# Will this change to a Trainium2 kernel pass its check?

The kernel runs 4 model parts in a row (aimv2, gmlpb, mamba370, rnnt) on the 8 cores of one Trainium2 chip. It is written with Tile and Bass and kept as a source tree under src/, which a build step joins into one file. The check builds it, runs it in the instruction-level simulator with the race detector on, and compares the outputs with a reference. The source before the change passes.

## The change

~~~diff
--- a/src/aimv2/attend.py
+++ b/src/aimv2/attend.py
@@ -54,10 +54,13 @@
         k, s, nc, b = self.k, self.s, self.k.nc, block(t)
         s.need(nc.tensor, f"C{t}_0", f"C{t}_1", "EV0", "EV1", "EV2")
         at = 128 * t - BLOCKS[b][0]
-        if at == 0:
+        if at == 0 and b < 2:
             s.take(nc.tensor, SUMS, f"PD{b}")
+            self.sums = k.bank[SUMS]
+        elif at == 0:
+            self.sums = self.take(f"P{t}", f"PD{b}")
         for r in range(TILES):
-            last = nc.tensor.matmul(k.bank[SUMS][:, at:at + 128], k["v"][:, r, :], k[f"pT{t % NT}"][:, r, :], start=r == 0, stop=r == TILES - 1)
+            last = nc.tensor.matmul(self.sums[:, at:at + 128], k["v"][:, r, :], k[f"pT{t % NT}"][:, r, :], start=r == 0, stop=r == TILES - 1)
         s.mark(f"P{t}", k.pe, last)
     def close(self, b):
         k, s, nc, (c0, n) = self.k, self.s, self.k.nc, BLOCKS[b]
@@ -84,7 +87,7 @@
         s.need(nc.vector, f"P{(BLOCKS[b][0] + BLOCKS[b][1]) // 128 - 1}", f"CN{b}")
         for blk, lo, cols, name, core, cores, off, w in CLASSES:
             if blk == b:
-                out, cells = k[name][:, core:core + cores, off:off + w], [t[:, lo:lo + cols] for t in (k.bank[SUMS], k["rb"])]
+                out, cells = k[name][:, core:core + cores, off:off + w], [t[:, lo:lo + cols] for t in (k.bank[SUMS] if b < 2 else self.sums, k["rb"])]
                 if w == A:
                     out, cells = out.rearrange("p c (i j) -> p c i j", i=STEPS), [t.rearrange("p (i c j) -> p c i j", i=STEPS, c=CORES) for t in cells]
                 else:
--- a/src/aimv2/attention.py
+++ b/src/aimv2/attention.py
@@ -8,16 +8,17 @@
 from src.common.lanes import Steps
 from src.common.pe import warm
 from src.common.section import behind, finished, section
-from src.gmlpb import offset
 from src.gmlpb.position import Turn, permute
 WEIGHTS = {1: "k", 2: "q", 3: "v"}
 FRONT = ("SQ0", "SQ1", "RT0", "SC0", "RT1", "T0", "SC1", "T1", "D0", "SQ2", "Wk", "D1", "RT2", "SC2", "k0a", "SQ3", "T2", "Wq", "RT3", "Ek0a",
          "D2", "q0a", "SC3", "SQ5", "T3", "Eq0a", "SQ4", "D3", "RT4", "SQ6", "SC4", "k0b", "SC5", "Ek0b", "T4", "SQ7", "q0b", "SQ8", "D4", "T5",
          "Eq0b", "RT6", "SC6", "D5", "SC7", "T6", "V0", "D6", "SQ9", "T7", "V1", "RT8", "D7", "SC8", "V2", "SC9", "T8", "D8", "V3", "T9", "k1", "D9",
          "Ek1", "EV0", "M0_0", "R0_0", "k2", "Ek2", "M0_1", "R0_1", "M0_2", "R0_2", "G0", "M1_0", "R1_0", "M1_1", "R1_1")
-BEHIND = {0: ("V4", "V5"), 1: ("V6", "V7", "EV1", "q1", "Eq1"), 2: ("V8", "V9", "EV2"), 5: ("CP0",), 6: ("q2", "Eq2"), 9: ("CP1",)}
-ACT_FIRST = {6: ("CN0",), 10: ("CN1",)}
-DVE_EARLY = {5: ("CL0",), 7: ("PD0",), 9: ("CL1",), 11: ("PD1",)}
+BEHIND = {0: ("q1",), 1: ("V4", "V5", "V6", "V7"), 2: ("V8", "V9"), 5: ("q2",), 6: ("CP0",), 10: ("CP1",)}
+ACT_FIRST = {7: ("CN0",)}
+ACT_AMONG = {1: ("Eq1",), 2: ("EV1",), 3: ("EV2",), 6: ("Eq2",)}
+DVE_EARLY = {7: ("PD0",)}
+DVE_LAST = {5: ("CL0",), 9: ("CL1",)}
 def frames():
     out = []
     for f in range(TILES + 1):
@@ -27,7 +28,7 @@
             out += [f"{step}{f}_{j}" for j in range(2) for step in "MR"]
         out += DVE_EARLY.get(f, ())
         if before:
-            out.append(f"X{f - 1}_0")
+            out += [f"X{f - 1}_0", *ACT_AMONG.get(f, ())]
         if last:
             out += [f"T{f - 2}_0", f"C{f - 2}_0", f"T{f - 2}_1"]
         if before:
@@ -36,10 +37,11 @@
             out.append(f"C{f - 2}_1")
         if here and f:
             out += [f"M{f}_2", f"R{f}_2", f"G{f}"]
+        out += DVE_LAST.get(f, ())
         if f >= 3:
             out.append(f"P{f - 3}")
         out += BEHIND.get(f, ())
-    return out + ["CL2", "T9_0", "C9_0", "T9_1", "C9_1", "PD1", "P8", "CP2", "CN2", "P9", "PD2"]
+    return out + ["CN1", "CL2", "T9_0", "C9_0", "T9_1", "C9_1", "PD1", "P8", "CP2", "CN2", "P9", "PD2"]
 def attention(k):
     nc = k.nc
     with section(k, "aimv2_attention"):
@@ -67,7 +69,7 @@
         heads.scale("v", w["v"], nc.gpsimd, k.pool)
         steps = {"SQ": norm.square, "RT": norm.root, "SC": norm.scale, "D": norm.drain, "V": heads.values, "EV": heads.values_out,
                  "M": attend.scores, "R": attend.reduce, "G": attend.gather, "X": attend.weights, "T": norm.turn, "C": attend.copy, "P": attend.product,
-                 "CL": attend.close, "CP": attend.spread, "CN": attend.spread_out, "PD": attend.place, "WS": lambda t: offset.row_sum(k, s, t)}
+                 "CL": attend.close, "CP": attend.spread, "CN": attend.spread_out, "PD": attend.place}
         def run(names):
             for name in names:
                 if name in ("Wk", "Wq"):
@@ -94,26 +96,22 @@
         run(frames())
         k.pe.hold(nc.sync)
         k.stream.issue("up4")
-        turn, banks = Turn(k), k.bank[0:5]
-        s.need(nc.tensor, "X9_2", "CN2")
+        turn, banks = Turn(k), [k.bank[b] for b in range(5) if b != attend.bank["P8"]]
+        s.need(nc.tensor, "X9_2", "C9_0")
         k.pool.hold(nc.tensor, permuted)
         vector_lane.hold(nc.tensor, rows)
-        spread = vectors.spread_out(k, banks[4], vectors.spread(k, banks[4]))
-        turn.tiles(banks[0:4], 4)
-        run([f"WS{t}" for t in (4, 5, 6, 7, 0, 1, 2, 3)])
+        spread = vectors.spread_out(k, k.bank[5], vectors.spread(k, k.bank[5]))
+        turn.tiles(banks, 4)
         s.need(nc.gpsimd, "V9", "q2")
         permute(k, range(4))
-        for h in range(2):
-            k.stream.release(f"wp{h}", k.pool, k.pool.n if h == 0 else permuted, also=[s.at[f"WS{4 * h + 3}"]])
-        k.stream.issue("gu5")
+        left = k.pool.n
         vector_lane.hold(nc.gpsimd, rows)
-        diagonal = offset.diagonal(k, s)
         turned = [turn.copy(nc.vector, k.dve) for _ in range(4)]
         k.act.hold(nc.tensor, spread)
-        s.need(nc.tensor, "PD1", "PD2")
+        s.need(nc.tensor, "PD1", "PD2", "CN2")
         columns = vectors.turn(k, k.bank[5:7])
         warm(k, k.bank[7], 5)
-        finished(k, ["wsum", "wdiag", "prow"], (k.pool, diagonal))
+        finished(k, ["wp0", "wp1", "prow"], (k.pool, left), (vector_lane, rows))
         finished(k, "wposT", turned[-1])
         finished(k, "send1a", s.at["PD1"])
         finished(k, "send1b", s.at["PD2"])
--- a/src/aimv2/dense.py
+++ b/src/aimv2/dense.py
@@ -3,6 +3,7 @@
 from src.aimv2.project import Own
 from src.common import vectors
 from src.common.dims import ACT, GELU, LN_EXP, SILU
+from src.common.lanes import Steps
 from src.common.section import behind as ending, finished, section
 from src.gmlpb import dense_in, offset
 from src.gmlpb.loads import constants
@@ -14,6 +15,12 @@
     nc = k.nc
     with section(k, "aimv2_dense"):
         own, turn = Own(k), Turn(k)
+        sums = Steps(k)
+        for h in (1, 0):
+            for c in range(4):
+                offset.row_sum(k, sums, 4 * h + c)
+            k.stream.release(f"wp{h}", *sums.at[f"WS{4 * h + 3}"])
+        diagonal = offset.diagonal(k, sums)
         k.stream.issue("wzv")
         rows = constants(k, k.io[0])
         own.last_sums()
@@ -54,6 +61,7 @@
         seconds = [k.bank[b] for b in (5, 7, 0)]
         dense_in.open_second(k, seconds)
         places = [k.bank[b] for b in (1, 2, 3, 6)]
+        k.pool.hold(nc.tensor, diagonal)
         counts += [offset.product(k, i, places[i]) for i in range(3)]
         ready = dense_in.norm_in(k, [(lambda i=i, p=p: first_out(k, 0, *p, counts[i]), p[1]) for i, p in enumerate(pieces)], k.bank[4])
         nc.scalar.preload_act_table_set(GELU)
~~~

## Review

The diff moves row sums WS and the wp0/wp1 releases from attention.py into dense.py, and picks four banks by attend.bank["P8"]. The first question is what attend.py does with bank, take, SUMS and the waits before each take, since the third block's sums now lie in a taken bank.

~~~text
$ cat -n src/aimv2/attend.py | sed -n '1,80p'
1	from src.aimv2.config import BLOCKS, CLASSES, TILES
2	from src.aimv2.plan import NP, NT
3	from src.aimv2.qkv import chunk
4	from src.common.dims import A, ACT, ALU, AX, BF16, CORES, STEPS
5	TURNED, SUMS = (5, 6), 7
6	HALVES = (0, 4, TILES)
7	def block(t):
8	    return next(b for b, (c0, n) in enumerate(BLOCKS) if c0 <= 128 * t < c0 + n)
9	class Attend:
10	    def __init__(self, k, s, banks):
11	        self.k, self.s, self.banks, self.turn, self.bank = k, s, banks, 0, {}
12	    def take(self, name, reader):
13	        b = self.bank[name] = self.banks[self.turn % len(self.banks)]
14	        self.turn += 1
15	        self.s.take(self.k.nc.tensor, b, reader)
16	        return self.k.bank[b]
17	    def scores(self, t, j):
18	        k, s, nc, (c0, n) = self.k, self.s, self.k.nc, BLOCKS[j]
19	        s.need(nc.tensor, chunk("q", t), *sorted({chunk("k", r) for r in range(c0 // 128, (c0 + n) // 128)}))
20	        bank = self.take(f"M{t}_{j}", f"X{t}_{j}")
21	        s.mark(f"M{t}_{j}", k.pe, nc.tensor.matmul(bank[:, 0:n], k["qT"][:, 128 * t:128 * t + 128], k["kT"][:, c0:c0 + n], start=True, stop=True))
22	    def reduce(self, t, j):
23	        k, s, n = self.k, self.s, BLOCKS[j][1]
24	        s.need(k.nc.vector, f"M{t}_{j}")
25	        s.mark(f"R{t}_{j}", k.dve, k.nc.vector.tensor_reduce(k["mx"][:, t, j:j + 1], k.bank[self.bank[f"M{t}_{j}"]][:, 0:n], AX.X, ALU.max, negate=True))
26	    def gather(self, t):
27	        k, s, mx = self.k, self.s, self.k["mx"]
28	        s.need(k.nc.vector, *[f"R{t}_{j}" for j in range(3)])
29	        s.mark(f"G{t}", k.dve, k.nc.vector.scalar_tensor_tensor(k["nm"][:, t:t + 1], mx[:, t, 0:1], mx[:, t, 1:2], mx[:, t, 2:3], ALU.min, ALU.min))
30	    def weights(self, t, j):
31	        k, s, nc, (c0, n) = self.k, self.s, self.k.nc, BLOCKS[j]
32	        s.need(nc.scalar, f"G{t}")
33	        if j == 0:
34	            s.take(nc.scalar, f"p{t % NP}", f"T{t}_1")
35	        src = k.bank[self.bank[f"M{t}_{j}"]][:, 0:n]
36	        s.mark(f"X{t}_{j}", k.act, nc.scalar.activation(k[f"p{t % NP}"][:, c0:c0 + n], src, ACT.Exp, bias=k["nm"][:, t:t + 1], accum_out=k["sums"][:, t, j:j + 1]))
37	    def turned(self, t, h):
38	        k, s, nc, bank = self.k, self.s, self.k.nc, TURNED[h]
39	        s.need(nc.tensor, f"X{t}_{2 * h}")
40	        s.take(nc.tensor, bank, f"C{t}_{h}")
41	        ps = k.bank[bank][:].bitcast(BF16)
42	        for i, r in enumerate(range(*HALVES[h:h + 2])):
43	            last = nc.tensor.transpose(ps[:, 128 * i:128 * i + 128], k[f"p{t % NP}"][:, 128 * r:128 * r + 128], k["ident"][:])
44	        s.mark(f"T{t}_{h}", k.pe, last)
45	    def copy(self, t, h):
46	        k, s, nc = self.k, self.s, self.k.nc
47	        engine, lane, copy = (nc.vector, k.dve, nc.vector.tensor_copy) if h else (nc.scalar, k.act, nc.scalar.copy)
48	        s.need(engine, f"T{t}_{h}")
49	        s.take(engine, f"pT{t % NT}_{h}", f"P{t}")
50	        lo, hi = HALVES[h:h + 2]
51	        src = k.bank[TURNED[h]][:].bitcast(BF16)[:, 0:128 * (hi - lo)].rearrange("p (r q) -> p r q", q=128)
52	        s.mark(f"C{t}_{h}", lane, copy(k[f"pT{t % NT}"][:, lo:hi, :], src))
53	    def product(self, t):
54	        k, s, nc, b = self.k, self.s, self.k.nc, block(t)
55	        s.need(nc.tensor, f"C{t}_0", f"C{t}_1", "EV0", "EV1", "EV2")
56	        at = 128 * t - BLOCKS[b][0]
57	        if at == 0:
58	            s.take(nc.tensor, SUMS, f"PD{b}")
59	        for r in range(TILES):
60	            last = nc.tensor.matmul(k.bank[SUMS][:, at:at + 128], k["v"][:, r, :], k[f"pT{t % NT}"][:, r, :], start=r == 0, stop=r == TILES - 1)
61	        s.mark(f"P{t}", k.pe, last)
62	    def close(self, b):
63	        k, s, nc, (c0, n) = self.k, self.s, self.k.nc, BLOCKS[b]
64	        t0, t1 = c0 // 128, (c0 + n) // 128
65	        s.need(nc.vector, *[f"X{t}_{j}" for t in range(t0, t1) for j in range(3)])
66	        k.dve.hold(nc.vector, k.dve(nc.vector.tensor_reduce(k["rinv"][:, t0:t1], k["sums"][:, t0:t1, 0:3], AX.X, ALU.add)))
67	        k.dve.hold(nc.vector, k.dve(nc.vector.reciprocal(k["rinv"][:, t0:t1], k["rinv"][:, t0:t1])))
68	        s.take(nc.vector, "diag", f"CP{b}")
69	        for t in range(t0, t1):
70	            last = nc.vector.tensor_scalar(k["diag"][:, t - t0, :], k["ident"][:], k["rinv"][:, t:t + 1], None, ALU.mult)
71	        s.mark(f"CL{b}", k.dve, last)
72	    def spread(self, b):
73	        k, s, cnt = self.k, self.s, BLOCKS[b][1] // 128
74	        s.need(k.nc.tensor, f"CL{b}")
75	        s.take(k.nc.tensor, TURNED[1], f"CN{b}")
76	        s.mark(f"CP{b}", k.pe, k.nc.tensor.matmul(k.bank[TURNED[1]][:, 0:128 * cnt], k["ones"][:], k["diag"][:, 0:cnt, :], start=True, stop=True))
77	    def spread_out(self, b):
78	        k, s, n = self.k, self.s, BLOCKS[b][1]
79	        s.need(k.nc.scalar, f"CP{b}")
80	        s.take(k.nc.scalar, "rb", f"PD{b}")
~~~

Lines 12-16 show take hands out the next bank of the ring and waits for its named last reader; spread takes bank TURNED[1], which is 6, at line 75, naming CN as its next reader, and writes it at line 76. What does attention.py build around the frames: the ring, the permute, the releases and the tail?

~~~text
$ cat -n src/aimv2/attention.py | sed -n '43,122p'
43	def attention(k):
44	    nc = k.nc
45	    with section(k, "aimv2_attention"):
46	        s = Steps(k)
47	        norm, attend = Norm(k, s), Attend(k, s, range(5))
48	        heads = Heads(k, s)
49	        nc.scalar.preload_act_table_set(LN_EXP)
50	        ready = consts.first(k)
51	        ga, w, own_lane, vector_lane = k.io[TILES], dict(zip("kqv", k.io[TILES + 1:TILES + 4])), k.io[TILES + 4], k.io[TILES + 5]
52	        for i in range(TILES):
53	            x_tile(k, i)
54	            if i == 0:
55	                gain(k, ga)
56	            if i in WEIGHTS:
57	                qkv_weight(k, WEIGHTS[i], w[WEIGHTS[i]])
58	        k.stream.issue("wo0")
59	        k.core = nc.sync.partition_id()
60	        k.stream.issue("gate4")
61	        k.pool.hold(nc.tensor, ready)
62	        k.pool.hold(nc.scalar, ready)
63	        k.pool.hold(nc.vector, ready)
64	        warm(k, k.bank[7], 8)
65	        ga.hold(nc.gpsimd)
66	        s.mark("ga", k.pool, nc.gpsimd.tensor_copy(k["ga"][:], k["garows"][:]))
67	        heads.scale("v", w["v"], nc.gpsimd, k.pool)
68	        steps = {"SQ": norm.square, "RT": norm.root, "SC": norm.scale, "D": norm.drain, "V": heads.values, "EV": heads.values_out,
69	                 "M": attend.scores, "R": attend.reduce, "G": attend.gather, "X": attend.weights, "T": norm.turn, "C": attend.copy, "P": attend.product,
70	                 "CL": attend.close, "CP": attend.spread, "CN": attend.spread_out, "PD": attend.place, "WS": lambda t: offset.row_sum(k, s, t)}
71	        def run(names):
72	            for name in names:
73	                if name in ("Wk", "Wq"):
74	                    heads.scale(name[1], w[name[1]], nc.vector, k.dve)
75	                elif name[0] in "kq":
76	                    heads.project(name)
77	                elif name[0:2] in ("Ek", "Eq"):
78	                    heads.project_out(name[1:])
79	                else:
80	                    kind = name.rstrip("0123456789_")
81	                    at = [int(n) for n in name[len(kind):].split("_")]
82	                    (attend.turned if kind == "T" and len(at) == 2 else steps[kind])(*at)
83	        pid = nc.gpsimd.partition_id()
84	        rows = vectors.load(k, vector_lane, pid)
85	        run(FRONT)
86	        s.need(nc.gpsimd, "SQ7")
87	        k.pool.hold(nc.gpsimd)
88	        consts.rest(k)
89	        k.pool.hold(nc.gpsimd)
90	        permute(k, range(4, 8))
91	        permuted = k.pool.n
92	        s.need(nc.gpsimd, "SC9")
93	        own = own_rows(k, own_lane, pid)
94	        run(frames())
95	        k.pe.hold(nc.sync)
96	        k.stream.issue("up4")
97	        turn, banks = Turn(k), k.bank[0:5]
98	        s.need(nc.tensor, "X9_2", "CN2")
99	        k.pool.hold(nc.tensor, permuted)
100	        vector_lane.hold(nc.tensor, rows)
101	        spread = vectors.spread_out(k, banks[4], vectors.spread(k, banks[4]))
102	        turn.tiles(banks[0:4], 4)
103	        run([f"WS{t}" for t in (4, 5, 6, 7, 0, 1, 2, 3)])
104	        s.need(nc.gpsimd, "V9", "q2")
105	        permute(k, range(4))
106	        for h in range(2):
107	            k.stream.release(f"wp{h}", k.pool, k.pool.n if h == 0 else permuted, also=[s.at[f"WS{4 * h + 3}"]])
108	        k.stream.issue("gu5")
109	        vector_lane.hold(nc.gpsimd, rows)
110	        diagonal = offset.diagonal(k, s)
111	        turned = [turn.copy(nc.vector, k.dve) for _ in range(4)]
112	        k.act.hold(nc.tensor, spread)
113	        s.need(nc.tensor, "PD1", "PD2")
114	        columns = vectors.turn(k, k.bank[5:7])
115	        warm(k, k.bank[7], 5)
116	        finished(k, ["wsum", "wdiag", "prow"], (k.pool, diagonal))
117	        finished(k, "wposT", turned[-1])
118	        finished(k, "send1a", s.at["PD1"])
119	        finished(k, "send1b", s.at["PD2"])
120	        finished(k, ["rows", "cols", "urows", "ucols"], (vector_lane, rows), (k.dve, columns))
121	        finished(k, ["brows", "blhs", "spread", "h0"], (vector_lane, rows), (k.act, spread))
122	        finished(k, ["xo_0", "xo_1"], (own_lane, own))
~~~

Line 98 used to wait on CN2 and now waits on C9_0, with bank 5 for the spread; gu5 is no longer issued at line 108. Where are wp0, wp1, wsum, wdiag, wposT, gu5, wzv and prow placed, issued and released across the tree?

~~~text
$ grep -rnE '"(wp0|wp1|wsum|wdiag|wposT|gu5|wzv|up4|gate4|prow)"|wp\{|wp[01]|wsum|wdiag' src
src/aimv2/dense.py:17:        k.stream.issue("wzv")
src/aimv2/dense.py:88:        finished(k, "wposT", turned)
src/aimv2/attention.py:60:        k.stream.issue("gate4")
src/aimv2/attention.py:96:        k.stream.issue("up4")
src/aimv2/attention.py:107:            k.stream.release(f"wp{h}", k.pool, k.pool.n if h == 0 else permuted, also=[s.at[f"WS{4 * h + 3}"]])
src/aimv2/attention.py:108:        k.stream.issue("gu5")
src/aimv2/attention.py:116:        finished(k, ["wsum", "wdiag", "prow"], (k.pool, diagonal))
src/aimv2/attention.py:117:        finished(k, "wposT", turned[-1])
src/aimv2/loads.py:13:FIRST += [("gu5", [128, 2, 8, 256], _two(2560, 256))]
src/aimv2/gate_up.py:13:    return "gu5", k["gu5"][:, which, :, 128 * (f - 20):128 * (f - 20) + 128]
src/aimv2/gate_up.py:30:                k.stream.release("gu5", k.pe, k.pe.n)
src/common/vectors.py:17:    "prow": (RECV + 8704, [128, 768], BF16),
src/common/vectors.py:50:    lane.dma(start(out=k["prow"][96:97, :], in_=ins["gmlpb_b_pos0"].rearrange("t o -> o t")))
src/gmlpb/plan.py:9:    "wposT": (W + 20480, [128, RUNS, T], BF16),
src/gmlpb/plan.py:11:    "wsum": (CONST + 4448, [ABC, CORES], F32),
src/gmlpb/plan.py:12:    "wdiag": (W + 62720, [ABC + 1, CORES, ABC], BF16),
src/gmlpb/offset.py:5:    nc, name = k.nc, f"wp{t // 4}"
src/gmlpb/offset.py:8:    s.mark(f"WS{t}", k.act, nc.scalar.activation(k["junk"][0:ABC, 0:768], k[name][:, t % 4, :], ACT.Copy, accum_out=k["wsum"][:, t:t + 1]))
src/gmlpb/offset.py:10:    g, d, copy = k.nc.gpsimd, k["wdiag"], k.nc.gpsimd.tensor_copy
src/gmlpb/offset.py:12:    g.tensor_tensor(d[0:ABC], k["ident"][0:ABC, 0:ABC].unsqueeze(1).to_broadcast([ABC, CORES, ABC]), k["wsum"][:].unsqueeze(2).to_broadcast([ABC, CORES, ABC]), ALU.mult)
src/gmlpb/offset.py:13:    out, src = d[ABC:ABC + 1], k["prow"][ABC:ABC + 1, :]
src/gmlpb/offset.py:20:        last = k.nc.tensor.matmul(bank[rows, 0:384], k["spread"][0:ABC + 1, B_S][:, cols], k["wdiag"][:, 4 * th:4 * th + 4, :], start=True, stop=True)
src/gmlpb/loads.py:23:POSITION = [(f"wp{h}", [ABC, 4, T], _w_pos(h)) for h in range(2)]
src/gmlpb/position.py:6:        name = f"wp{t // 4}"
src/gmlpb/position.py:29:        return lane, lane(copy(k["wposT"][:, :, ABC * t:ABC * t + ABC], ps))
src/gmlpb/spatial.py:13:        recv, wposT = k["recv2"], k["wposT"]
src/mamba370/weights.py:10:    name, src, n = ("wpg", k["wpg"], 260) if part == 2 else ("wzv", k["wzv"][:, part], 256)
src/mamba370/loads.py:13:W_IN = [("wzv", [128, 2, 8, 256], _zv), ("wpg", [128, 8, 260], _pg), ("wf", [128, 4, 772], None)]
~~~

The new code in dense.py calls offset.row_sum and offset.diagonal with a fresh Steps. What do these functions read, write and wait for, and which lanes do they return?

~~~text
$ cat -n src/gmlpb/offset.py | sed -n '1,75p'
1	from src.common.dims import A, AB, ABC, ACT, ALU, CORES
2	from src.common.vectors import B_S
3	from src.gmlpb.config import parts
4	def row_sum(k, s, t):
5	    nc, name = k.nc, f"wp{t // 4}"
6	    k.stream.ready(nc.scalar, name)
7	    s.take(nc.scalar, "junk", f"WS{t}")
8	    s.mark(f"WS{t}", k.act, nc.scalar.activation(k["junk"][0:ABC, 0:768], k[name][:, t % 4, :], ACT.Copy, accum_out=k["wsum"][:, t:t + 1]))
9	def diagonal(k, s):
10	    g, d, copy = k.nc.gpsimd, k["wdiag"], k.nc.gpsimd.tensor_copy
11	    s.need(g, "WS3", "WS7")
12	    g.tensor_tensor(d[0:ABC], k["ident"][0:ABC, 0:ABC].unsqueeze(1).to_broadcast([ABC, CORES, ABC]), k["wsum"][:].unsqueeze(2).to_broadcast([ABC, CORES, ABC]), ALU.mult)
13	    out, src = d[ABC:ABC + 1], k["prow"][ABC:ABC + 1, :]
14	    copy(out[:, :, 0:A].rearrange("o c (i j) -> o c i j", i=10), src[:, 0:480].rearrange("o (i c j) -> o c i j", i=10, c=CORES))
15	    copy(out[:, :, A:AB], src[:, 480:512].rearrange("o (c r) -> o c r", c=CORES))
16	    return k.pool(copy(out[:, :, AB:ABC], src[:, 512:768].rearrange("o (c r) -> o c r", c=CORES)))
17	def product(k, i, bank):
18	    q, th = divmod(i, 2)
19	    for rows, cols in parts(q):
20	        last = k.nc.tensor.matmul(bank[rows, 0:384], k["spread"][0:ABC + 1, B_S][:, cols], k["wdiag"][:, 4 * th:4 * th + 4, :], start=True, stop=True)
21	    return k.pe(last)
22	def product_out(k, i, bank, count, engine, lane):
23	    q, th = divmod(i, 2)
24	    k.pe.hold(engine, count)
25	    copy = engine.copy if engine is k.nc.scalar else engine.tensor_copy
26	    return lane, lane(copy(k["goff"][:, q, 384 * th:384 * th + 384], bank[:, 0:384]))
~~~

offset.row_sum writes junk and wsum on the scalar engine and diagonal reads prow on gpsimd; both now run in aimv2_dense. Where are junk, the W, CONST and RECV regions and other tiles on those bytes defined?

~~~text
$ grep -rnE '"junk"|RECV \+|RECV,|RECV =|RECV\b.*=|\(RECV|CONST \+|CONST =|\bW \+|\bW =|\bW,|^W\b' src
src/aimv2/norm.py:18:            s.take(nc.scalar, "junk", f"SQ{i}")
src/aimv2/norm.py:19:            s.mark(f"SQ{i}", k.act, nc.scalar.activation(k["junk"][:], xt[:], ACT.Square, scale=1 / 32, accum_out=out))
src/aimv2/plan.py:7:    "hT": (W, [128, 8, T], BF16),
src/aimv2/plan.py:8:    "wqkv": (W + 20480, [128, 3, 8, 128], BF16),
src/aimv2/plan.py:9:    "qT": (W + 26624, [128, T], BF16),
src/aimv2/plan.py:10:    "kT": (W + 29184, [128, T], BF16),
src/aimv2/plan.py:11:    "v": (W + 31744, [128, 10, 128], BF16),
src/aimv2/plan.py:12:    "garows": (W + 34400, [128, 8], BF16),
src/aimv2/plan.py:13:    "ga": (W + 34400 + 256, [128, 8], F32),
src/aimv2/plan.py:14:    "stats1": (W + 34688, [128, 2, 16], F32),
src/aimv2/plan.py:15:    "junk": (W + 34816, [128, DIM], BF16),
src/aimv2/plan.py:16:    "squares": (W + 31744, [128, DIM], BF16),
src/aimv2/plan.py:17:    **{f"xn{i}": (W + 36864 + 2048 * i, [128, DIM], BF16) for i in range(XN)},
src/aimv2/plan.py:18:    **{f"xt{i}": (W + 45056 + 2048 * i, [128, DIM], BF16) for i in range(TILES)},
src/aimv2/plan.py:19:    **{f"p{i}": (W + 36864 + 2560 * i, [128, T], BF16) for i in range(NP)},
src/aimv2/plan.py:20:    **{f"pT{i}": (W + 45056 + 2560 * i, [128, TILES, 128], BF16) for i in range(NT)},
src/aimv2/plan.py:21:    "diag": (W + 52736, [128, 4, 128], BF16),
src/aimv2/plan.py:22:    "rb": (W + 53760, [128, 512], F32),
src/aimv2/plan.py:23:    "send1a": (RECV + 14848, [128, 8, ABC], BF16),
src/aimv2/plan.py:25:    "mx": (CONST + 5216, [128, 10, 4], F32),
src/aimv2/plan.py:26:    "nm": (CONST + 5376, [128, 10], F32),
src/aimv2/plan.py:27:    "rinv": (CONST + 5440, [128, 10], F32),
src/aimv2/plan.py:28:    "sums": (CONST + 4480, [128, 10, 4], F32),
src/aimv2/plan.py:29:    "recv1a": (RECV, [128, 8, ABC], BF16),
src/aimv2/plan.py:30:    "recv1b": (RECV + 1536, [128, 8, D], BF16),
src/aimv2/plan.py:31:    "x1_0": (W, [ABC, DIM], F32),
src/aimv2/plan.py:32:    "x1_1": (W + 4096, [128, 512], F32),
src/aimv2/plan.py:33:    "h2_0": (W + 6144, [ABC, DIM], BF16),
src/aimv2/plan.py:34:    "h2_1": (W + 8192, [128, 512], BF16),
src/aimv2/plan.py:35:    "h2T": (W + 9216, [128, 8, OWN], BF16),
src/aimv2/plan.py:36:    "y0_0": (W + 12352, [ABC, DIM], BF16),
src/aimv2/plan.py:37:    "y0_1": (W + 14400, [128, 512], BF16),
src/aimv2/plan.py:38:    "stats2": (W + 15424, [128, 16], F32),
src/aimv2/plan.py:39:    "hid": (W + 32768, [128, 22, OWN], BF16),
src/aimv2/plan.py:40:    "sg0": (W + 39808, [128, 3, OWN], BF16),
src/aimv2/plan.py:41:    "sg1": (W + 40768, [128, 3, OWN], BF16),
src/aimv2/plan.py:42:    "x1p": (W + 39808, [ABC, 512], F32),
src/aimv2/plan.py:43:    "dth": (W + 6144, [128, 5, D], BF16),
src/aimv2/plan.py:44:    "dpart": (W + 39808, [128, 5, D], F32),
src/aimv2/plan.py:45:    "xo_0": (W + 59136, [ABC, DIM], BF16),
(143 lines in all)
~~~

The same offset lines call s.need, s.take and s.mark and k.stream.ready, and section frames both functions. Where are finished, section, release, issue, ready and the Steps class defined?

~~~text
$ grep -rnE '^class |def (finished|section|release|issue|ready|need|take|mark|behind|hold|own|last_sums|constants|warm)\b' src/common
src/common/section.py:3:def section(k, name):
src/common/section.py:18:def finished(k, names, *at):
src/common/section.py:25:def behind(k):
src/common/kit.py:4:class Banks:
src/common/kit.py:13:class Kit:
src/common/arena.py:12:class Arena:
src/common/stream.py:4:class Stream:
src/common/stream.py:15:    def take(self, engine):
src/common/stream.py:25:    def issue(self, upto):
src/common/stream.py:34:    def ready(self, engine, *names):
src/common/stream.py:38:    def release(self, name, lane, count, last=True, also=()):
src/common/lanes.py:1:class Lane:
src/common/lanes.py:12:    def hold(self, engine, count=None):
src/common/lanes.py:17:class Ring:
src/common/lanes.py:21:    def take(self, *engines):
src/common/lanes.py:30:class Steps:
src/common/lanes.py:33:    def need(self, engine, *names):
src/common/lanes.py:37:    def mark(self, name, lane, inst):
src/common/lanes.py:39:    def take(self, engine, buffer, reader):
src/common/pe.py:18:class Feed:
src/common/pe.py:23:    def take(self, n=1):
src/common/pe.py:37:def warm(k, bank, n, columns=512):
~~~

Those lines place junk at W + 34816 inside hid, which runs from W + 32768, and end at xo_0, W + 59136; the earlier grep has wdiag at W + 62720. The Stream methods take, issue, ready and release begin in src/common/stream.py at lines 15, 25, 34 and 38. What do issue, ready and release do, and does issue of wzv cover gu5?

~~~text
$ cat -n src/common/stream.py | sed -n '1,60p'
1	from src.common.arena import RING, SLOT, SLOTS
2	from src.common.lanes import Lane
3	from src.common.section import finished
4	class Stream:
5	    def __init__(self, k, loads, slots):
6	        self.k, self.loads, self.next = k, loads, 0
7	        self.lane = [Lane(k.tc, f"slot{s}") for s in range(SLOTS + 1)]
8	        self.slot = {load[0]: s for load, s in zip(loads, slots, strict=True)}
9	        self.holder, self.freed = {}, set()
10	        self.credit, self.arrival = {}, {}
11	        k.lanes += self.lane
12	        k.loose |= set(self.lane)
13	    def restart(self):
14	        self.credit, self.arrival = {}, {}
15	    def take(self, engine):
16	        name, shape, _ = self.loads[self.next]
17	        s = self.slot[name]
18	        old = self.holder.get(s)
19	        assert old is None or old in self.freed, f"{name} would overwrite {old}, which is still in use"
20	        for lane, count in self.credit.pop(s, ()):
21	            lane.hold(engine, count)
22	        self.holder[s] = name
23	        self.next += 1
24	        return self.k.place(name, RING + SLOT * s, shape)
25	    def issue(self, upto):
26	        k = self.k
27	        while upto not in self.holder.values() or self.holder[self.slot[upto]] != upto:
28	            name, _, parts = self.loads[self.next]
29	            t, lane = self.take(k.nc.sync), self.lane[self.slot[name]]
30	            for where, src in parts(k):
31	                lane.dma(k.nc.sync.dma_start(out=t[where], in_=src))
32	            self.arrival[name] = lane.n
33	            finished(k, name, (lane, lane.n))
34	    def ready(self, engine, *names):
35	        for name in names:
36	            if name in self.arrival:
37	                self.lane[self.slot[name]].hold(engine, self.arrival[name])
38	    def release(self, name, lane, count, last=True, also=()):
39	        s = self.slot[name]
40	        arrived = [(self.lane[s], self.arrival[name])] if name in self.arrival else []
41	        finished(self.k, name, *arrived, (lane, count), *also)
42	        if last:
43	            self.credit[s] = ((lane, count), *also)
44	            self.freed.add(name)
~~~

The diff calls the row sums and the two releases before issue of wzv in src/aimv2/dense.py. Which work follows them on scalar, gpsimd, vector and tensor, and which lines read wdiag or wait for the sums?

~~~text
$ cat -n src/aimv2/dense.py | sed -n '1,80p'
1	from src.aimv2 import gate_up
2	from src.aimv2.down import first_out, first_sums
3	from src.aimv2.project import Own
4	from src.common import vectors
5	from src.common.dims import ACT, GELU, LN_EXP, SILU
6	from src.common.section import behind as ending, finished, section
7	from src.gmlpb import dense_in, offset
8	from src.gmlpb.loads import constants
9	from src.gmlpb.position import Turn
10	from src.mamba370 import weights
11	EARLY = 3
12	ISSUE = {1: "down01", 2: "win1", 4: "win2", 5: "down10"}
13	def dense(k):
14	    nc = k.nc
15	    with section(k, "aimv2_dense"):
16	        own, turn = Own(k), Turn(k)
17	        k.stream.issue("wzv")
18	        rows = constants(k, k.io[0])
19	        own.last_sums()
20	        own.sums(0)
21	        own.last_root()
22	        c = own.sums(1)
23	        k.pe.hold(nc.sync, c)
24	        k.stream.issue("wpg")
25	        ready = [own.last_turn(k.bank[6])]
26	        own.root()
27	        turn.tiles(k.bank[4:6], 0)
28	        for lane, c in ready:
29	            lane.hold(nc.tensor, c)
30	        gate_up.ahead(k, 0, (k.bank[0], k.bank[1]))
31	        ready += own.turn((k.bank[7], k.bank[6]))
32	        gate_up.ahead(k, 1, (k.bank[2], k.bank[3]))
33	        k.stream.take(nc.vector)
34	        nc.scalar.preload_act_table_set(SILU)
35	        for _ in range(2):
36	            copied = turn.copy(nc.scalar, k.act)
37	        def behind(g):
38	            if g in ISSUE:
39	                k.stream.issue(ISSUE[g])
40	            if g == 1:
41	                weights.halves(k)
42	            if 2 <= g <= 4:
43	                weights.fold(k, g - 2)
44	        ready = gate_up.gate_up(k, ready, behind)
45	        nc.scalar.preload_act_table_set(LN_EXP)
46	        k.act(nc.scalar.activation(k["hf"][:], k["spread"][:, vectors.A_LOG], ACT.Exp))
47	        copied[0].hold(nc.tensor, copied[1])
48	        k.dve.hold(nc.tensor, ready[-2])
49	        weights.tap_diagonals(k)
50	        pieces = [(k.bank[6], slice(0, 384)), (k.bank[4], slice(384, 512))]
51	        counts = [first_sums(k, 0, bank, cols=cols, late=(gate_up.GROUPS[-1][0], ready[-1])) for bank, cols in pieces]
52	        k.io[0].hold(nc.tensor, rows)
53	        k.io[0].hold(nc.vector, rows)
54	        seconds = [k.bank[b] for b in (5, 7, 0)]
55	        dense_in.open_second(k, seconds)
56	        places = [k.bank[b] for b in (1, 2, 3, 6)]
57	        counts += [offset.product(k, i, places[i]) for i in range(3)]
58	        ready = dense_in.norm_in(k, [(lambda i=i, p=p: first_out(k, 0, *p, counts[i]), p[1]) for i, p in enumerate(pieces)], k.bank[4])
59	        nc.scalar.preload_act_table_set(GELU)
60	        k.dve.hold(nc.tensor, ready - 4)
61	        counts.append(offset.product(k, 3, places[3]))
62	        engines = ((nc.scalar, k.act), (nc.vector, k.dve))
63	        added = [offset.product_out(k, i, places[i], counts[2 + i], *engines[i % 2]) for i in range(4)]
64	        finished(k, "goff", *added[2:])
65	        done = dense_in.second_half(k, ready, seconds)
66	        nc.scalar.preload_act_table_set(LN_EXP)
67	        c = dense_in.norm_second(k, done)
68	        ready = dense_in.rstd_second(k, c)
69	        send = dense_in.scale_second(k, ready)
70	        finished(k, "gvn", (k.dve, send))
71	        nc.scalar.preload_act_table_set(GELU)
72	        banks = [k.bank[b] for b in (3, 1, 2)]
73	        for lane, c in added:
74	            lane.hold(nc.tensor, c)
75	        counts = dense_in.first_half(k, banks)
76	        k.act.hold(nc.tensor, done[1])
77	        turn.tiles(seconds[0:2], 2)
78	        pairs = (k.bank[6], k.bank[4]), seconds[0:2]
79	        sums = gate_up.later(k, 0, pairs[0])
80	        k.pe.hold(nc.sync, sums[1])
~~~

The grep over src/common pointed to the Lane and Steps classes in src/common/lanes.py. What exactly do need, take, mark and hold do with a fresh Steps, with an unmarked reader, and with an iterable unpacked into the release?

~~~text
$ cat -n src/common/lanes.py | sed -n '1,50p'
1	class Lane:
2	    def __init__(self, tc, name):
3	        self.sem, self.n, self.seen = tc.alloc_semaphore(name), 0, {}
4	    def restart(self):
5	        self.n, self.seen = 0, {}
6	    def __call__(self, inst, by=1):
7	        inst.then_inc(self.sem, by)
8	        self.n += by
9	        return self.n
10	    def dma(self, inst):
11	        return self(inst, 16)
12	    def hold(self, engine, count=None):
13	        count = self.n if count is None else count
14	        if count > self.seen.get(engine.engine, 0):
15	            engine.wait_ge(self.sem, count)
16	            self.seen[engine.engine] = count
17	class Ring:
18	    def __init__(self, items):
19	        self.items, self.turn = list(items), -1
20	        self.credit = [None] * len(self.items)
21	    def take(self, *engines):
22	        self.turn += 1
23	        credit = self.credit[self.turn % len(self.items)]
24	        for lane, count in credit or ():
25	            for engine in engines:
26	                lane.hold(engine, count)
27	        return self.items[self.turn % len(self.items)]
28	    def give(self, *credit):
29	        self.credit[self.turn % len(self.items)] = credit
30	class Steps:
31	    def __init__(self, k):
32	        self.k, self.at, self.reader = k, {}, {}
33	    def need(self, engine, *names):
34	        for name in names:
35	            lane, count = self.at[name]
36	            lane.hold(engine, count)
37	    def mark(self, name, lane, inst):
38	        self.at[name] = (lane, lane(inst))
39	    def take(self, engine, buffer, reader):
40	        if buffer in self.reader:
41	            self.need(engine, self.reader[buffer])
42	        self.reader[buffer] = reader
~~~

Lines 38 to 44 of stream.py and 22 of the new dense.py leave the credit of wp0 and wp1 on the row sum alone, without the pool count of the permute. Open: the permute read, junk inside hid, prow. What does src/common/section.py do at a section boundary and in finished?

~~~text
$ cat -n src/common/section.py | sed -n '1,45p'
1	from contextlib import contextmanager
2	@contextmanager
3	def section(k, name):
4	    for lane in k.lanes:
5	        lane.restart()
6	    k.stream.restart()
7	    k.used, k.early, done = {}, {}, {}
8	    with k.tc.tile_critical(name=name, done=done):
9	        yield
10	        ends = [(lane, lane.n) for lane in k.lanes if lane.n and lane not in k.loose]
11	        for tensor_name, tensor in k.used.items():
12	            for lane, count in k.early.get(tensor_name, ends):
13	                done.setdefault((lane.sem, count), []).append(tensor[:])
14	        for lane in k.lanes:
15	            if lane.n:
16	                done.setdefault((lane.sem, lane.n), [])
17	    k.used = None
18	def finished(k, names, *at):
19	    last = {}
20	    for lane, count in at:
21	        last[lane] = max(count, last.get(lane, 0))
22	    at = tuple(last.items())
23	    for n in [names] if isinstance(names, str) else names:
24	        k.early[n] = at
25	def behind(k):
26	    t = k["scrap"]
27	    k.dve(k.nc.vector.memset(t[0:1, 0:1], 0.0))
28	    k.act(k.nc.scalar.copy(t[32:33, 0:1], k["eps"][32:33, :]))
29	    if k.pool.n:
30	        k.pool.hold(k.nc.gpsimd)
31	        k.pool(k.nc.gpsimd.memset(t[64:65, 0:1], 0.0))
~~~

The Kit class in src/common/kit.py hands out k[name], and k.place fills the stream slots. How does it give the junk, wsum and wp tiles in the second section, and what guards shared bytes such as junk and hid?

~~~text
$ cat -n src/common/kit.py | sed -n '1,70p'
1	from src.common.arena import Arena
2	from src.common.dims import BF16
3	from src.common.lanes import Lane
4	class Banks:
5	    def __init__(self, k):
6	        self.k = k
7	    def __getitem__(self, b):
8	        if isinstance(b, slice):
9	            return [self[i] for i in range(8)[b]]
10	        if self.k.used is not None:
11	            self.k.used[f"bank{b}"] = self.k.arena.bank[b]
12	        return self.k.arena.bank[b]
13	class Kit:
14	    def __init__(self, tc, ins, outs, plans):
15	        self.tc, self.nc = tc, tc.nc
16	        self.ins, self.outs = {n: t[:] for n, t in ins.items()}, [o[:] for o in outs]
17	        self.arena = Arena(tc.nc)
18	        self.bank = Banks(self)
19	        self.plan = {n: p for plan in plans for n, p in plan.items()}
20	        self.kept, self.used = {}, None
21	        self.core = None
22	        self.pe, self.act, self.dve, self.pool = self.engine_lanes = [Lane(tc, n) for n in ("pe", "act", "dve", "pool")]
23	        self.io = [Lane(tc, f"io{i}") for i in range(16)]
24	        self.lanes = [*self.engine_lanes, *self.io]
25	        self.loose = set(self.io)
26	    def place(self, name, offset, shape, dtype=BF16):
27	        t = self.kept[name] = self.arena.place(name, offset, shape, dtype)
28	        if self.used is not None:
29	            self.used[name] = t
30	        return t
31	    def __getitem__(self, name):
32	        if name not in self.kept:
33	            return self.place(name, *self.plan[name])
34	        if self.used is not None:
35	            self.used[name] = self.kept[name]
36	        return self.kept[name]
~~~

section.py lines 8 to 16 hand a done count for each used tile, and the diff gives wp0 and wp1 the pool count after both permutes. Lines 19 to 36 of kit.py give k[name] no wait. Open: which tiles lie on the bytes of junk, wsum, prow and wdiag, now written or read in aimv2_dense, and what does the permute read?

~~~text
$ grep -rnE 'CONST \+ (3[5-9]|4[0-4])[0-9]{2}|RECV \+ ([4-9][0-9]{3}|10[0-9]{3}),|W \+ 3[0-6][0-9]{3}|W \+ 6[0-4][0-9]{3}|def constants|k\[name\]\[|def permute|wp\{t' src
src/aimv2/down.py:44:    finished(k, name, (k.dve, k.dve(k.nc.vector.tensor_tensor(k[name][:], bank[:], k["x1_1"][:], ALU.add))))
src/aimv2/plan.py:11:    "v": (W + 31744, [128, 10, 128], BF16),
src/aimv2/plan.py:12:    "garows": (W + 34400, [128, 8], BF16),
src/aimv2/plan.py:13:    "ga": (W + 34400 + 256, [128, 8], F32),
src/aimv2/plan.py:14:    "stats1": (W + 34688, [128, 2, 16], F32),
src/aimv2/plan.py:15:    "junk": (W + 34816, [128, DIM], BF16),
src/aimv2/plan.py:16:    "squares": (W + 31744, [128, DIM], BF16),
src/aimv2/plan.py:17:    **{f"xn{i}": (W + 36864 + 2048 * i, [128, DIM], BF16) for i in range(XN)},
src/aimv2/plan.py:19:    **{f"p{i}": (W + 36864 + 2560 * i, [128, T], BF16) for i in range(NP)},
src/aimv2/plan.py:28:    "sums": (CONST + 4480, [128, 10, 4], F32),
src/aimv2/plan.py:39:    "hid": (W + 32768, [128, 22, OWN], BF16),
src/aimv2/plan.py:46:    "xo_1": (W + 61184, [128, 512], BF16),
src/aimv2/attend.py:87:                out, cells = k[name][:, core:core + cores, off:off + w], [t[:, lo:lo + cols] for t in (k.bank[SUMS], k["rb"])]
src/aimv2/gate_up.py:12:        return name, k[name][:, :, 128 * (f % 4):128 * (f % 4) + 128]
src/common/consts.py:15:    k.nc.gpsimd.memset(k[name][:], value)
src/common/consts.py:17:    t, g = k[name][:], k.nc.gpsimd
src/common/consts.py:25:    t, g = k[name][:], k.nc.gpsimd
src/common/vectors.py:12:    "urows": (CONST + 4032, [14, 128], BF16),
src/common/vectors.py:13:    "ucols": (CONST + 4384, [128, 14], F32),
src/common/vectors.py:14:    "brows": (RECV + 10240, [65, 202], BF16),
src/common/vectors.py:15:    "blhs": (RECV + 10752, [65, 128], BF16),
src/common/vectors.py:17:    "prow": (RECV + 8704, [128, 768], BF16),
src/common/vectors.py:18:    "hf": (CONST + 4352, [128, 4], F32),
src/common/vectors.py:28:        c = k.pool(nc.gpsimd.memset(k[name][at, cols], 0.0))
src/gmlpb/dense_in.py:34:            last = nc.tensor.matmul(ps[0:ABC, :], k["ghT"][:, kt, :], k[name][:, kt, c0:c0 + n], start=False, stop=kt == 3)
src/gmlpb/dense_in.py:57:                    last = nc.tensor.matmul(banks[g][lo:lo + n, ABC * i:ABC * i + ABC], k[name][:, kt, c0:c0 + n], k["ghT"][:, kt, :], start=kt == 0, stop=kt == 3)
src/gmlpb/plan.py:11:    "wsum": (CONST + 4448, [ABC, CORES], F32),
src/gmlpb/plan.py:12:    "wdiag": (W + 62720, [ABC + 1, CORES, ABC], BF16),
src/gmlpb/plan.py:22:    "uT": (W + 62112, [128, TILES, ABC], BF16),
src/gmlpb/plan.py:24:    "recv3_0": (RECV + 5632, [128, CORES, ABC], BF16),
src/gmlpb/plan.py:25:    "recv3_1": (RECV + 7168, [128, CORES, ABC], BF16),
src/gmlpb/offset.py:5:    nc, name = k.nc, f"wp{t // 4}"
src/gmlpb/offset.py:8:    s.mark(f"WS{t}", k.act, nc.scalar.activation(k["junk"][0:ABC, 0:768], k[name][:, t % 4, :], ACT.Copy, accum_out=k["wsum"][:, t:t + 1]))
src/gmlpb/loads.py:26:def constants(k, lane):
src/gmlpb/position.py:3:def permute(k, tiles):
src/gmlpb/position.py:6:        name = f"wp{t // 4}"
src/gmlpb/position.py:8:        src, out = k[name][:, t % 4, :], k[f"wpp{t}"][:].rearrange("p q (c t) -> p q c t", t=RUN)
src/mamba370/plan.py:11:    "mstats": (W + 64896, [128, 8], F32),
src/mamba370/plan.py:12:    "recv4": (RECV + 8704, [128, CORES, 4, AB], BF16),
src/mamba370/plan.py:18:    "parts": (CONST + 3744, [128, 4, 12], BF16),
(48 lines in all)
~~~

The grep showed wsum, prow and wdiag without an evident rival in the early part of aimv2_dense, and junk inside hid. It did not print where wpp0 to wpp7 lie, and the lines that write hid in gate_up.py were not read. Which outcome does the check give?

## Verdict

1. The change moves the row sums, wp0 and wp1 releases and wdiag into aimv2_dense, reorders frames, and puts block 2 products in a ring bank.
2. Block 2 sums: take (attend.py:12-16) waits for the ring bank's last reader. The turn excludes that bank; the other four have X readers, and X9_2 is awaited.
3. Bank 5 for the spread: C9_0 is its last copy (attend.py:47-52) and is awaited. Bank 6: CN2 and PD1 are awaited before vectors.turn. Bank 7: PD1 precedes warm.
4. wp0 and wp1: the new credit names only the row sum. The permute ended in the section before, and finished gives both tiles the pool count left. The loads that reuse their slots likely wait for it, since section.py:8-16 hands these counts to Tile.
5. gu5 is no longer issued in attention. Stream.issue (stream.py:25-33) loads in order up to wzv, likely including gu5, after both releases. Its wait is on scalar work that opens the section, so no cycle is seen.
6. wdiag: diagonal needs WS3 and WS7; the new pool hold precedes offset.product. Its prow bytes meet recv4 of a later layer.
7. junk (W + 34816) lies inside hid (W + 32768). Scalar writes junk first; hid likely follows SILU on scalar. This weighs most and is open, as gate_up.py writers were not read.
8. Open too: places of wpp tiles, the destination of constants, and exact frame order. None looks wrong, so a pass is likely.

Forecast: passes.

## The check

~~~text
tile_stack_aimv2_gmlpb_mamba370_rnnt.py: 51 modules, 2275 lines
Relative error of output 0 in the simulator: 3.613e-03
Relative error of output 1 in the simulator: 5.555e-03
Relative error of output 2 in the simulator: 7.398e-03
Relative error of output 3 in the simulator: 8.639e-03
1 passed
~~~

## What the pass rests on

The check passed with all four outputs compared. The choice of four banks without that of P8 looks the likeliest pillar, since PD2 reads P8's bank late. What does Turn.tiles write to the banks it is given, what does it wait for, and where do wpp tiles come from?

~~~text
$ cat -n src/gmlpb/position.py | sed -n '1,35p'
1	from src.common.dims import ABC, BF16
2	from src.gmlpb.config import RUN, RUNS
3	def permute(k, tiles):
4	    g, copy = k.nc.gpsimd, k.nc.gpsimd.tensor_copy
5	    for t in tiles:
6	        name = f"wp{t // 4}"
7	        k.stream.ready(g, name)
8	        src, out = k[name][:, t % 4, :], k[f"wpp{t}"][:].rearrange("p q (c t) -> p q c t", t=RUN)
9	        last = src[:, 512:768].rearrange("p (c r) -> p c r", c=8)
10	        copy(out[:, :, :, 0:10], src[:, 0:480].rearrange("p (i c j) -> p j c i", i=10, c=8))
11	        copy(out[:, 0:4, :, 10], src[:, 480:512].rearrange("p (c r) -> p r c", c=8))
12	        copy(out[:, 4:6, :, 10], last[:, :, 0:2].rearrange("p c r -> p r c"))
13	        k.pool(copy(out[:, :, :, 11:16], last[:, :, 2:32].rearrange("p c (t q) -> p q c t", q=RUNS)))
14	class Turn:
15	    def __init__(self, k):
16	        self.k, self.open = k, []
17	    def tiles(self, banks, first):
18	        k = self.k
19	        for t, bank in enumerate(banks, first):
20	            ps = bank[:].bitcast(BF16)[:, 0:RUNS * ABC].rearrange("p (q t) -> p q t", q=RUNS)
21	            for q in range(RUNS):
22	                last = k.nc.tensor.transpose(ps[:, q], k[f"wpp{t}"][:, q, :], k["ident"][0:ABC, 0:ABC])
23	            self.open.append((t, ps, k.pe(last)))
24	    def copy(self, engine, lane):
25	        k = self.k
26	        t, ps, count = self.open.pop(0)
27	        k.pe.hold(engine, count)
28	        copy = engine.copy if engine is k.nc.scalar else engine.tensor_copy
29	        return lane, lane(copy(k["wposT"][:, :, ABC * t:ABC * t + ABC], ps))
~~~

The bank P8 receives depends on how many takes precede it in the ring of range(5) set at attention.py line 49. Which lines in src/aimv2/project.py take banks from this ring?

~~~text
$ grep -rnE '\.take\(|Heads\(|\.turn\b|self\.bank|k\.bank' src/aimv2/project.py
14:                last = nc.tensor.matmul(k.bank[2][D * n:D * n + D, :], k["recv1b"][:, h, :], k[f"wo{h // 4}"][:, h % 4, 512 * n:512 * n + 512], start=h == 0, stop=h == 7)
16:        k.dve.hold(nc.scalar, k.dve(nc.vector.tensor_tensor(k["x1_1"][:], k.bank[2][:], k["xo_1"][:], ALU.add)))
21:            last = nc.tensor.matmul(k.bank[n][0:ABC, :], k["recv1a"][:, h, :], k[f"wo{h // 4}"][:, h % 4, cols], start=h == 0, stop=h == 7)
24:        k.dve.hold(nc.scalar, k.dve(nc.vector.tensor_tensor(k["x1_0"][:, cols], k.bank[n][0:ABC, :], k["xo_0"][:, cols], ALU.add)))
33:        c = k.pe(nc.tensor.matmul(k.bank[3][:, 0:1], k["fold"][:], st[:, 4:5], start=True, stop=True))
34:        k.act.hold(nc.vector, rstd(k, st[:, 5:6], k.bank[3][:, 0:1], [(k.pe, c)]))
~~~

The diff shows parts of frames(). What is the full body of frames() in the changed attention.py?

~~~text
$ cat -n src/aimv2/attention.py | sed -n '12,50p'
12	WEIGHTS = {1: "k", 2: "q", 3: "v"}
13	FRONT = ("SQ0", "SQ1", "RT0", "SC0", "RT1", "T0", "SC1", "T1", "D0", "SQ2", "Wk", "D1", "RT2", "SC2", "k0a", "SQ3", "T2", "Wq", "RT3", "Ek0a",
14	         "D2", "q0a", "SC3", "SQ5", "T3", "Eq0a", "SQ4", "D3", "RT4", "SQ6", "SC4", "k0b", "SC5", "Ek0b", "T4", "SQ7", "q0b", "SQ8", "D4", "T5",
15	         "Eq0b", "RT6", "SC6", "D5", "SC7", "T6", "V0", "D6", "SQ9", "T7", "V1", "RT8", "D7", "SC8", "V2", "SC9", "T8", "D8", "V3", "T9", "k1", "D9",
16	         "Ek1", "EV0", "M0_0", "R0_0", "k2", "Ek2", "M0_1", "R0_1", "M0_2", "R0_2", "G0", "M1_0", "R1_0", "M1_1", "R1_1")
17	BEHIND = {0: ("q1",), 1: ("V4", "V5", "V6", "V7"), 2: ("V8", "V9"), 5: ("q2",), 6: ("CP0",), 10: ("CP1",)}
18	ACT_FIRST = {7: ("CN0",)}
19	ACT_AMONG = {1: ("Eq1",), 2: ("EV1",), 3: ("EV2",), 6: ("Eq2",)}
20	DVE_EARLY = {7: ("PD0",)}
21	DVE_LAST = {5: ("CL0",), 9: ("CL1",)}
22	def frames():
23	    out = []
24	    for f in range(TILES + 1):
25	        here, before, last = f < TILES, f >= 1, f >= 2
26	        out += ACT_FIRST.get(f, ())
27	        if here and f > 1:
28	            out += [f"{step}{f}_{j}" for j in range(2) for step in "MR"]
29	        out += DVE_EARLY.get(f, ())
30	        if before:
31	            out += [f"X{f - 1}_0", *ACT_AMONG.get(f, ())]
32	        if last:
33	            out += [f"T{f - 2}_0", f"C{f - 2}_0", f"T{f - 2}_1"]
34	        if before:
35	            out += [f"X{f - 1}_1", f"X{f - 1}_2"]
36	        if last:
37	            out.append(f"C{f - 2}_1")
38	        if here and f:
39	            out += [f"M{f}_2", f"R{f}_2", f"G{f}"]
40	        out += DVE_LAST.get(f, ())
41	        if f >= 3:
42	            out.append(f"P{f - 3}")
43	        out += BEHIND.get(f, ())
44	    return out + ["CN1", "CL2", "T9_0", "C9_0", "T9_1", "C9_1", "PD1", "P8", "CP2", "CN2", "P9", "PD2"]
45	def attention(k):
46	    nc = k.nc
47	    with section(k, "aimv2_attention"):
48	        s = Steps(k)
49	        norm, attend = Norm(k, s), Attend(k, s, range(5))
50	        heads = Heads(k, s)
~~~

Attend.take is called in attend.py for the thirty scores and then P8, over range(5), so P8 gets turn 30 (10 tiles by 3 blocks), which is bank 30 mod 5 = 0. Lines 18 to 23 of position.py write the banks with no wait of their own. Does the exclusion of P8's bank carry the safety?

The list of turn banks in attention.py leaves out attend.bank["P8"], which is bank 0. It keeps the wpp4 transposes off the bank where P8 and P9 hold the block 2 sums until PD2 on vector has read them. The tensor engine waits for X9_2, C9_0, the permute and the rows, and for PD2 only after turn.tiles. With banks 0 to 3, the first transposes write bank 0 while PD2 may still read it, as nothing orders the two. The race detector should report a write and a read of bank 0.

~~~diff
--- a/src/aimv2/attention.py
+++ b/src/aimv2/attention.py
@@ -96,7 +96,7 @@
         run(frames())
         k.pe.hold(nc.sync)
         k.stream.issue("up4")
-        turn, banks = Turn(k), [k.bank[b] for b in range(5) if b != attend.bank["P8"]]
+        turn, banks = Turn(k), k.bank[0:4]
         s.need(nc.tensor, "X9_2", "C9_0")
         k.pool.hold(nc.tensor, permuted)
         vector_lane.hold(nc.tensor, rows)
~~~

The build should go through and the simulator should stop with PsumBankConflict in aimv2_attention: the tensor engine's transposes into PSUM bank 0 against the vector engine's reads of it in PD2.

~~~text
tile_stack_aimv2_gmlpb_mamba370_rnnt.py: 51 modules, 2275 lines
E   concourse.bass_interp.WorkerRaceCondition: Worker process crashed during simulation: 1 (exit code 1), 2 (exit code 1), 3 (exit code 1), 4 (exit code 1), 5 (exit code 1), 6 (exit code 1), 7 (exit code 1), 8 (exit code 1)
E   Worker 1 raised bass_rust.PsumBankConflict: PSUM bank conflict (core 0): DVE READ(bank0) and the earlier PE WRITE(bank0) both use PSUM bank 0, partitions 0-31, and nothing orders them: the earlier instruction is PE instruction #472 and engine DVE is only synchronized with PE instructions through #465. Two engines may not access one 2048-byte PSUM bank within the same 32-partition quadrant at the same time, reads included and whether or not their bytes overlap (here partitions 0-127 on PE and 0-127 on DVE): the bank is one single-ported RAM per partition and the hardware does not arbitrate. On trn2 the NEFF runs to completion and NRT reports TRAINIUM_NC_ERROR_TYPE_PSUM_COLLISION (NRT_EXEC_COMPLETED_WITH_ERR, code 1004), a colliding read can return corrupted data and a colliding Activation or DVE write is mostly dropped; measured for every pairing of a PE write, an Activation read or write and a DVE read or write in one block, clean across quadrants and across banks. Order the two with a semaphore wait, or put them on different banks. (neuron-cc's scheduler fences such pairs, in a 
E   Prior Instruction I-1243 :  PE Matmult out=[dt.bfloat16@bank0_set+480:[[1024, 128], [1, 96]]] in=[dt.bfloat16@timed_kernel/ident_101_set:[[128, 96], [1, 96]], dt.bfloat16@timed_kernel/wpp4_610_set+640:[[768, 96], [1, 128]]] start_tensor_calc=True stop_tensor_calc=True is_transpose=True tile_size=(128, 128) tile_position=(0, 0)  update:S[pe]++1 layer=timed_kernel
E   Current Instruction I-1226 : DVE TensorTensor wait:S[act]>=77 out=[dt.bfloat16@timed_kernel/send1b_1195_set+256:[[512, 128], [1, 256]]] in=[dt.float32@bank0_set:[[512, 128], [1, 256]], dt.float32@timed_kernel/rb_970_set:[[512, 128], [1, 256]]] op=AluOpType.mult  update:S[dve]++1 layer=timed_kernel
E   Prior WRITE AP: PhysicalAccessPattern(ap=[[1024, 128], [1, 96]], offset=480, dtype=dt.bfloat16, dynamic_ap_info=None, memref='bank0', memsetref='bank0_set', shape_register=None, bass_ap=None)
E   Current READ AP: PhysicalAccessPattern(ap=[[512, 128], [1, 256]], offset=0, dtype=dt.float32, dynamic_ap_info=None, memref='bank0', memsetref='bank0_set', shape_register=None, bass_ap=None)
E   Prior Instruction Traceback:
E     File "test_sim_stack_aimv2_gmlpb_mamba370_rnnt.py", line 1161, in test_tile_stack_aimv2_gmlpb_mamba370_rnnt
E       _rtest()
E     File "test_sim_stack_aimv2_gmlpb_mamba370_rnnt.py", line 867, in test_tile_stack_aimv2_gmlpb_mamba370_rnnt
E       _ret = tile_stack_aimv2_gmlpb_mamba370_rnnt_kernel(tc, ins, outs)
E     File "src/main.py:26, in tile_stack_aimv2_gmlpb_mamba370_rnnt_kernel
E       schedule__run(k)
E     File "src/schedule.py:25, in schedule__run
E       aimv2_attention__attention(k)
E     File "src/aimv2/attention.py:104, in aimv2_attention__attention
E       turn.tiles(banks, 4)
E     File "src/gmlpb/position.py:22, in tiles
E       last = k.nc.tensor.transpose(ps[:, q], k[f"wpp{t}"][:, q, :], k["ident"][0:common_dims__ABC, 0:common_dims__ABC])
E   Current Instruction Traceback:
E     File "test_sim_stack_aimv2_gmlpb_mamba370_rnnt.py", line 1161, in test_tile_stack_aimv2_gmlpb_mamba370_rnnt
E       _rtest()
E     File "test_sim_stack_aimv2_gmlpb_mamba370_rnnt.py", line 867, in test_tile_stack_aimv2_gmlpb_mamba370_rnnt
E       _ret = tile_stack_aimv2_gmlpb_mamba370_rnnt_kernel(tc, ins, outs)
E     File "src/main.py:26, in tile_stack_aimv2_gmlpb_mamba370_rnnt_kernel
E       schedule__run(k)
E     File "src/schedule.py:25, in schedule__run
E       aimv2_attention__attention(k)
E     File "src/aimv2/attention.py:96, in aimv2_attention__attention
E       run(aimv2_attention__frames())
E     File "src/aimv2/attention.py:84, in run
E       (attend.turned if kind == "T" and len(at) == 2 else steps[kind])(*at)
E     File "src/aimv2/attend.py:95, in place
E       last = nc.vector.tensor_tensor(out, *cells, common_dims__ALU.mult)
E   (The other workers' errors are in this exception's `raised`, and on stderr.)
1 failed
~~~

## Why

In src/aimv2/attention.py the list of banks for turn.tiles leaves out attend.bank["P8"], which is bank 0, where P8 and P9 put the block 2 sums that PD2 reads on the vector engine. The tensor engine's need for PD2 stands after turn.tiles. With k.bank[0:4] instead, the run stopped with PsumBankConflict: a transpose of wpp4 wrote bank 0, and nothing ordered it with PD2's read. The runs do not isolate the new frame order, the moved row sums, the wp0 and wp1 releases, the spread's bank 5 or the pool hold before offset.product.

In these runs the transposes of turn.tiles in aimv2_attention passed on banks that PD2 does not read, and failed when one wrote PD2's bank with no order between the two.

Read before the verdict: src/aimv2/attend.py:1-80, src/aimv2/attention.py:43-122, src/gmlpb/offset.py:1-75, src/common/stream.py:1-60, src/aimv2/dense.py:1-80, src/common/lanes.py:1-50, src/common/section.py:1-45, src/common/kit.py:1-70.
